# Will this change to a Trainium2 kernel pass its check?

The kernel runs 3 model parts in a row (wan, longf, mobilellm) on the 8 cores of one Trainium2 chip. It is written with Tile and Bass and kept as a source tree under src/, which a build step joins into one file. The check builds it, runs it in the instruction-level simulator with the race detector on, and compares the outputs with a reference. The source before the change passes.

## The change

~~~diff
--- a/src/wan/attention.py
+++ b/src/wan/attention.py
@@ -3,7 +3,7 @@
 from src.common.exchange import broadcast
 from src.common.lines import section
 from src.wan import config as C, memkv, mod
-HEAT = ((6, 4), (7, 4), (6, 3))
+HEAT = ((6, 0), (7, 2), (6, 3))
 REFILL = (1, "w_co0")
 def unit(kit, s, n):
     sb, (h, i) = kit.sb, divmod(n, C.TILES)
@@ -27,8 +27,11 @@
     with broadcast(kit, [mod.rows(kit, "mod_b"), *heads], kinds, patterns, late=[memkv.shared(kit)]):
         with section(kit, "wan attention") as s:
             s.claim(s.pool, sb["mod_b_row"], *(sb[f"mix{h}"] for h in range(C.HEADS)))
-            second = mod.Second(kit, s)
-            pipe = Attend(kit, s, [unit(kit, s, n) for n in range(C.HEADS * C.TILES)], "wide", lambda n: 6 + n % 2, HEAT, REFILL, step=second.step)
+            second, rest = mod.Second(kit, s), memkv.Rest(kit, s)
+            def step(n, place):
+                rest.step(n, place)
+                second.step(n, place)
+            pipe = Attend(kit, s, [unit(kit, s, n) for n in range(C.HEADS * C.TILES)], "wide", lambda n: 6 + n % 2, HEAT, REFILL, step=step)
             second.freed = pipe.freed
             pipe.run()
             s.finish(s.dve, sb["vecs"])
--- a/src/wan/memkv.py
+++ b/src/wan/memkv.py
@@ -34,17 +34,27 @@
     s.dve.after(s.act, n)
     s.dve.did(nc.vector.tensor_tensor(out=sb["mk"][:], in0=psum, in1=sb["g_ck"][:], op=ALU.mult))
     s.finish(s.dve, sb["mk"], sb["g_ck"], kit.ps[3])
-def values(kit, s, psum):
-    project(kit, s, "cv", psum)
-    s.act.after(s.pe)
-    return s.act.did(kit.nc.scalar.activation(kit.sb["memkv"][:, 3:6, :], psum.rearrange("p (a b) -> p a b", a=3), ACT.Copy))
-def turn(kit, s, psum, diag):
-    nc, sb = kit.nc, kit.sb
-    for h in range(3):
-        last = nc.tensor.matmul(psum[:, h * 128:(h + 1) * 128], lhsT=sb["mk"][:, h * 128:(h + 1) * 128], rhs=diag, start=True, stop=True)
-    s.pe.did(last)
-    s.act.after(s.pe)
-    return s.act.did(nc.scalar.activation(sb["memkv"][:, 0:3, :], psum.rearrange("p (a b) -> p a b", a=3), ACT.Copy))
+class Rest:
+    def __init__(self, kit, s):
+        self.kit, self.s = kit, s
+    def step(self, n, place):
+        kit, sb, (pe, act) = self.kit, self.kit.sb, (self.s.pe, self.s.act)
+        keys, values = kit.bank(5)[:, 0:C.G], kit.bank(4)[:, 0:C.G]
+        if (n, place) == (0, "last"):
+            for h in range(3):
+                last = kit.nc.tensor.matmul(keys[:, h * 128:(h + 1) * 128], lhsT=sb["mk"][:, h * 128:(h + 1) * 128], rhs=sb["diag_m"][:], start=True, stop=True)
+            self.turned = pe.did(last)
+            project(kit, self.s, "cv", values)
+            self.projected = pe.n
+            self.s.finish(pe, sb["mk"], sb["diag_m"], sb["x_half0"], sb["brow_g"], sb["ones_sq"])
+        if (n, place) == (1, "middle"):
+            for ready, psum, at in ((self.turned, keys, 0), (self.projected, values, 3)):
+                act.after(pe, ready)
+                act.did(kit.nc.scalar.activation(sb["memkv"][:, at:at + 3, :], psum.rearrange("p (a b) -> p a b", a=3), ACT.Copy))
+            self.emptied = act.n
+            self.s.finish(act, sb["memkv"])
+        if (n, place) == (2, "middle"):
+            pe.after(act, self.emptied)
 def shared(kit):
     flat = lambda x, dims: x[:].rearrange(f"{dims} a f -> {dims} (a f)")
     return flat(kit.sb["memkv_all"], "p r"), flat(kit.sb["memkv"], "p"), "repeat", "R p f -> S p R f"
--- a/src/wan/mod.py
+++ b/src/wan/mod.py
@@ -76,14 +76,14 @@
         self.cols, self.rows = kit.bank(6)[:, 0:24], kit.bank(7)[0:12, 0:256]
     def step(self, n, place):
         kit, sb, s = self.kit, self.kit.sb, self.s
-        if (n, place) == (0, "last"):
+        if (n, place) == (1, "middle"):
             self.summed = partial(kit, s, ["w_mod_b0", "w_mod_b1", "w_mod_b2"], lambda k, b: (k, 0, b), range(24), self.cols)
-        if (n, place) == (1, "middle"):
+        if (n, place) == (1, "last"):
             self.freed[6] = empty_cols(kit, s.dve, sb["mod_b"][:], self.cols, (s.pe, self.summed))
-        if (n, place) == (1, "last"):
+        if (n, place) == (2, "middle"):
             s.pe.after(s.dve, self.freed[6])
             self.turned = turn_cols(kit, s, sb["mod_b"][:], self.rows)
-        if (n, place) == (2, "middle"):
+        if (n, place) == (3, "middle"):
             self.freed[7] = empty_rows(kit, s.dve, sb["mod_b_row"][:], self.rows, (s.pe, self.turned))
             s.finish(s.dve, sb["mod_b"], sb["mod_b_row"])
             s.finish(s.pe, sb["cond"], sb["ident_f"])
--- a/src/wan/plan.py
+++ b/src/wan/plan.py
@@ -9,19 +9,19 @@
     ("gate_cols", [128, 24], BF, "w_o", "w_co"),
     ("mod", [128, 72], F32, "w_mod", "w_co"),
     ("mem", [128, D], BF, "w_mod", "w_qkv"), 
-    ("mk", [128, G], BF, "w_qkv", "w_qkv"), ("memkv", [128, 6, 128], BF, "w_qkv", "w_o"),
+    ("mk", [128, G], BF, "w_qkv", "w_attn"), ("memkv", [128, 6, 128], BF, "w_qkv", "w_o"),
     ("memkv_all", [128, 8, 6, 128], BF, "w_qkv", "w_cross"),
-    ("brow", [128, D], BF, "w_attn", "w_cq"), ("brow_g", [128, 768], BF, "w_mod", "w_qkv"),
+    ("brow", [128, D], BF, "w_attn", "w_cq"), ("brow_g", [128, 768], BF, "w_mod", "w_attn"),
     ("g_q", [128, G], BF, "w_mod", "w_qkv"), ("g_k", [128, G], BF, "w_mod", "w_qkv"), ("g_ck", [128, G], BF, "w_mod", "w_qkv"),
     ("g_cq", [128, D], BF, "w_attn", "w_cq"),
-    *((f"x_half{j}", [128, 2, D], BF, "w_mod", "w_q" if j else "w_qkv") for j in range(2)), *((f"ln_stat{i}", [128, 21], F32, "w_mod", "w_q") for i in range(TILES)), *((f"h_t{b}", [128, KT, 256], BF, "w_q", "w_qkv") for b in range(2)),
+    *((f"x_half{j}", [128, 2, D], BF, "w_mod", "w_q" if j else "w_attn") for j in range(2)), *((f"ln_stat{i}", [128, 21], F32, "w_mod", "w_q") for i in range(TILES)), *((f"h_t{b}", [128, KT, 256], BF, "w_q", "w_qkv") for b in range(2)),
     ("cos", [128, TILES, 64], BF, "w_mod", "w_q"), ("sin", [128, TILES, 64], BF, "w_mod", "w_q"),
     ("cos2", [128, TILES, 64, 2], BF, "w_q", "w_qkv"), ("sin2", [128, TILES, 64, 2], BF, "w_q", "w_qkv"),
     ("raw", [128, 2, G], BF, "w_q", "w_qkv"), ("rope_a", [128, 2, G], BF, "w_q", "w_qkv"), ("rope_b", [128, 2, G], BF, "w_q", "w_qkv"),
     ("rot", [128, 2, TILES, G], BF, "w_q", "w_qkv"), ("square", [128, 512], BF, "w_q", "w_cq"),
     ("ssq", [128, 9], F32, "w_q", "w_qkv"), ("sum_k_row", [4, 128], F32, "w_q", "w_qkv"), ("sum_k_rows", [32, 128], F32, "w_q", "w_qkv"), ("sum_row", [5, 128], F32, "w_qkv", "w_qkv"), ("sum_rows", [40, 128], F32, "w_qkv", "w_qkv"),
     ("rstd", [128, 9], F32, "w_qkv", "w_qkv"), ("stat", [128, 64], F32, "w_o", "w_co"),
-    ("diag_k", [128, 4, 128], BF, "w_qkv", "w_qkv"), ("diag_q", [128, 4, 128], BF, "w_qkv", "w_qkv"), ("diag4", [128, 4, 128], BF, "w_o", "w_cross"), ("diag_m", [128, 128], BF, "w_qkv", "w_qkv"),
+    ("diag_k", [128, 4, 128], BF, "w_qkv", "w_qkv"), ("diag_q", [128, 4, 128], BF, "w_qkv", "w_qkv"), ("diag4", [128, 4, 128], BF, "w_o", "w_cross"), ("diag_m", [128, 128], BF, "w_qkv", "w_attn"),
     *((f"k_{o}{h}", [128, 512], BF, "w_qkv", "w_attn") for h in range(HEADS) for o in ("own", "oth")),
     ("v_own", [128, TILES, G], BF, "w_qkv", "w_attn"), ("v_oth", [128, TILES, G], BF, "w_qkv", "w_attn"),
     *((f"q_t{h}", [128, 512], BF, "w_qkv", "w_attn") for h in range(HEADS)),
--- a/src/wan/qkv.py
+++ b/src/wan/qkv.py
@@ -183,14 +183,9 @@
             dve.did(nc.vector.tensor_scalar(out=rstd[:, 4:8], in0=rstd[:, 4:8], scalar1=C.SCALE, scalar2=None, op0=ALU.mult))
             dve.after(dve)
             ready = [diagonal(kit, s, sb["diag_q"][:, i, :], rstd[:, 4 + i:5 + i]) for i in range(C.TILES)]
-            last = diagonal(kit, s, sb["diag_m"][:], rstd[:, 8:9])
-            memkv.values(kit, s, kit.bank(6)[:, 0:C.G])
-            s.touch(act, 6)
+            diagonal(kit, s, sb["diag_m"][:], rstd[:, 8:9])
             feature_major(kit, s, QUERIES, "q_t", (3, 4, 5), sb["diag_q"], ready, (None, (act, free[2]), (act, free[3])))
-            pe.after(dve, last)
-            memkv.turn(kit, s, kit.bank(7)[:, 0:C.G], sb["diag_m"][:])
-            s.touch(act, 7)
-            s.finish(act, sb["memkv"], sb["eps6"], rstd)
+            s.finish(act, sb["eps6"], rstd)
             s.finish(dve, sb["diag_q"], sb["diag_m"], rstd)
-            s.finish(pe, sb["h_t0"], sb["h_t1"], sb["ones_sq"], sb["brow_g"], sb["x_half0"], sb["rot"], sb["sum_rows"], sb["pick"], sb["ident"], sb["mk"], sb["diag_k"], sb["diag_q"], sb["diag_m"], *kit.ps)
+            s.finish(pe, sb["h_t0"], sb["h_t1"], sb["rot"], sb["sum_rows"], sb["pick"], sb["ident"], sb["diag_k"], sb["diag_q"], *kit.ps)
 
~~~

## Review

The diff moves the memory keys and values into attention steps on banks 4 and 5, and delays the modulation steps. Starting from the hunk in src/wan/attention.py: how are Attend, the broadcast with its late argument, and the section laid out there, and which banks does the lambda give to the units?

~~~text
$ cat -n src/wan/attention.py | sed -n '1,60p'
1	from src.common.attend import Attend, Part, Unit
2	from src.common.base import ALU
3	from src.common.exchange import broadcast
4	from src.common.lines import section
5	from src.wan import config as C, memkv, mod
6	HEAT = ((6, 4), (7, 4), (6, 3))
7	REFILL = (1, "w_co0")
8	def unit(kit, s, n):
9	    sb, (h, i) = kit.sb, divmod(n, C.TILES)
10	    o = kit.bank(6 + n % 2)[:, 0:128]
11	    head = slice(h * 128, (h + 1) * 128)
12	    def store(dve):
13	        count = dve.did(dve.engine.tensor_scalar(
14	            out=sb[f"mix{h}"][:, 2 * i:2 * i + 2, :], in0=o.rearrange("p (r j) -> p r j", r=2), scalar1=sb["vecs"][:, 90 + h:91 + h], scalar2=None, op0=ALU.add))
15	        if i == C.TILES - 1:
16	            s.finish(dve, sb[f"mix{h}"])
17	        return count
18	    part = Part(
19	        q=sb[f"q_t{h}"][:, i * 128:(i + 1) * 128], keys=[sb[f"k_own{h}"][:], sb[f"k_oth{h}"][:]],
20	        values=[sb[v][:, b, head] for v in ("v_own", "v_oth") for b in range(4)], out=o,
21	    )
22	    return Unit([part], store)
23	def run(kit):
24	    sb = kit.sb
25	    heads = [(sb[f"mix_all{h}"][:], sb[f"mix{h}"][:]) for h in range(C.HEADS)]
26	    kinds, patterns = ["repeat"] + ["rearrange"] * C.HEADS, ["R p f -> S (R p) f"] + ["R p S j -> S p R j"] * C.HEADS
27	    with broadcast(kit, [mod.rows(kit, "mod_b"), *heads], kinds, patterns, late=[memkv.shared(kit)]):
28	        with section(kit, "wan attention") as s:
29	            s.claim(s.pool, sb["mod_b_row"], *(sb[f"mix{h}"] for h in range(C.HEADS)))
30	            second = mod.Second(kit, s)
31	            pipe = Attend(kit, s, [unit(kit, s, n) for n in range(C.HEADS * C.TILES)], "wide", lambda n: 6 + n % 2, HEAT, REFILL, step=second.step)
32	            second.freed = pipe.freed
33	            pipe.run()
34	            s.finish(s.dve, sb["vecs"])
35	            pipe.finish(*(sb[f"{name}{h}"] for name in ("q_t", "k_own", "k_oth") for h in range(C.HEADS)), sb["v_own"], sb["v_oth"])
~~~

Lines 10 and 31 put the outputs on banks 6 and 7, lines 27 to 31 show the broadcast with memkv.shared passed late, and Attend takes HEAT and step. Following the Attend import at line 1: which banks hold scores and transposes, and when is step called?

~~~text
$ cat -n src/common/attend.py | sed -n '85,164p'
85	        dve.did(dve.engine.reciprocal(out=self.columns(n, 2, 0, count), in_=self.columns(n, 1, 0, count)))
86	        dve.after(dve)
87	        for j in range(count):
88	            last = dve.engine.tensor_scalar(out=self.diag(n, j), in0=self.kit.sb["ident"][:], scalar1=self.columns(n, 2, j), scalar2=None, op0=ALU.mult)
89	        self.ready[n] = dve.did(last)
90	    def diag(self, n, j):
91	        return self.kit.sb["diag"][:, n % 3, j, :]
92	    def turn(self, n):
93	        pe, act, dve, u = self.s.pe, self.s.act, self.s.dve, self.units[n]
94	        pe.after(dve, self.ready[n])
95	        back = 1 if self.wide else 2
96	        if n >= back:
97	            for line, count in self.emptied[n - back]:
98	                pe.after(line, count)
99	        t, prob, ends = self.turned_at(n), self.prob(n), {}
100	        for j, part in enumerate(u.parts):
101	            for b in range(part.at, part.at + part.width, 128):
102	                last = pe.engine.matmul(t[:, b:b + 128], lhsT=prob[:, b:b + 128], rhs=self.diag(n, j), start=True, stop=True)
103	                if b == 384:
104	                    ends[512] = pe.did(last)
105	        ends[u.width] = self.turned[n] = ends.get(u.width) or pe.did(last)
106	        out = self.turns[:, n % 3, 0:u.width]
107	        shared = self.wide and (n % 3 == 1 or n == len(self.units) - 1)
108	        split = [(act, 0, 512), (dve, 512, 1024)] if shared else [(act, 0, u.width)]
109	        self.emptied[n] = []
110	        for line, lo, hi in split:
111	            if n >= 3:
112	                line.after(pe, self.mixed[n - 3])
113	            line.after(pe, ends[hi])
114	            copy = line.engine.activation(out[:, lo:hi], t[:, lo:hi], ACT.Copy) if line is act else line.engine.tensor_copy(out[:, lo:hi], t[:, lo:hi])
115	            self.emptied[n].append((line, line.did(copy)))
116	            self.s.touch(line, *((4 + lo // 512, 4 + (hi - 1) // 512) if self.wide else (3 + n % 2,)))
117	    def mix(self, n):
118	        pe, u = self.s.pe, self.units[n]
119	        bank = self.out_bank(n)
120	        if bank in self.freed:
121	            pe.after(self.s.dve, self.freed[bank])
122	        for line, count in self.emptied[n]:
123	            pe.after(line, count)
124	        for part in u.parts:
125	            for b, v in enumerate(part.values):
126	                at = part.at + 128 * b
127	                last = pe.engine.matmul(part.out, lhsT=v, rhs=self.turns[:, n % 3, at:at + 128], start=b == 0, stop=b == len(part.values) - 1)
128	        self.mixed[n] = pe.did(last)
129	    def store(self, n):
130	        dve, u, bank = self.s.dve, self.units[n], self.out_bank(n)
131	        if u.store:
132	            dve.after(self.s.pe, self.mixed[n])
133	            self.freed[bank] = u.store(dve)
134	            self.s.touch(dve, bank)
135	    def run(self):
136	        last = len(self.units) - 1
137	        for n in range(last + 5):
138	            for m in ([n] if self.back == 2 else [0, 1] if n == 0 else [n + 1]):
139	                if m <= last:
140	                    self.scores(m)
141	            if n == self.refill[0]:
142	                self.s.refill(self.s.pe, self.scored[n], self.refill[1])
143	            if n < len(self.heat):
144	                warm(self.kit, self.s, *self.heat[n])
145	            if 0 <= n - 1 <= last:
146	                self.exp(n - 1)
147	            if 0 <= n - 2 <= last:
148	                self.diagonal(n - 2)
149	            if 0 <= n - 4 <= last:
150	                self.store(n - 4)
151	            if n <= last:
152	                self.top(n)
153	            self.step(n, "middle")
154	            if 0 <= n - 2 <= last:
155	                self.turn(n - 2)
156	            if 0 <= n - 3 <= last:
157	                self.mix(n - 3)
158	            self.step(n, "last")
159	    def finish(self, *read):
160	        kit, s = self.kit, self.s
161	        s.finish(s.dve, kit.sb["att_stat"], kit.sb["diag"], kit.sb["ident"], self.turns)
162	        s.finish(s.act, self.probs, self.turns)
163	        s.finish(s.pe, self.probs, kit.sb["ident"], self.turns, *[kit.sb["heat"]] * bool(self.heat), *read)
~~~

Lines 99 to 105 put turned data on PSUM, and lines 108 to 116 copy it out of banks 4 and 5 in the wide case; lines 143 to 158 run warm before step middle, with turn(0) after step middle of n=2. Hazards: the warm of bank 6 at n=2 against DVE still emptying cols; a warm count of 0; keys and values against turn(0); queue order. What do the constructor, scores, exp and top in this file wait for?

~~~text
$ cat -n src/common/attend.py | sed -n '1,80p'
1	from src.common.base import ACT, ALU, AX
2	from src.common.warm import warm
3	class Part:
4	    def __init__(self, q, keys, values, out, masks=()):
5	        self.q, self.keys, self.values, self.out, self.masks = q, keys, values, out, masks
6	        self.width = 128 * len(values)
7	class Unit:
8	    def __init__(self, parts, store, ready=None):
9	        self.parts, self.store, self.ready, at = parts, store, ready, 0
10	        for part in parts:
11	            part.at, part.cut = at, slice(at, at + part.width)
12	            at += part.width
13	        self.width = at
14	def columns_of(k):
15	    return k.shape[1] if len(k.shape) == 2 else k.shape[1] * k.shape[2]
16	class Attend:
17	    def __init__(self, kit, s, units, tag, out_bank, heat=(), refill=(None, None), banks=(0, 1, 2), step=None):
18	        wide = tag == "wide"
19	        self.banks, self.step = banks, step or (lambda n, place: None)
20	        self.back = 2 if wide else len(banks)
21	        self.refill = refill
22	        self.kit, self.s, self.units, self.wide, self.out_bank, self.heat = kit, s, units, wide, out_bank, heat
23	        self.probs, self.turns = kit.sb[f"prob_{tag}"], kit.sb[f"prob_t_{tag}"]
24	        self.scored, self.topped, self.exped, self.ready, self.turned, self.emptied, self.mixed = ({} for _ in range(7))
25	        self.freed = {}
26	    def score_banks(self, n):
27	        return (2 * (n % 2), 2 * (n % 2) + 1) if self.wide else (self.banks[n % self.back],)
28	    def scores_at(self, n):
29	        return self.kit.pair(n % 2) if self.wide else self.kit.bank(self.banks[n % self.back])
30	    def turned_at(self, n):
31	        return self.kit.pair(2) if self.wide else self.kit.bank(3 + n % 2)
32	    def scores(self, n):
33	        pe, u = self.s.pe, self.units[n]
34	        if u.ready:
35	            pe.after(*u.ready())
36	        if n >= self.back:
37	            pe.after(self.s.act, self.exped[n - self.back])
38	        for part in u.parts:
39	            if part.at:
40	                pe.after(pe, pe.did(last))
41	            p, at = self.scores_at(n)[:, part.cut], 0
42	            for k in part.keys:
43	                width = columns_of(k)
44	                masks = [(b, m) for b, m in part.masks if at <= 128 * b < at + width]
45	                last = pe.engine.matmul(p[:, at:at + width], lhsT=part.q, rhs=k, start=True, stop=not masks)
46	                for j, (b, m) in enumerate(masks):
47	                    last = pe.engine.matmul(p[:, 128 * b:128 * b + 128], lhsT=self.kit.sb["ident"][:], rhs=self.kit.sb[m][:], start=False, stop=j == len(masks) - 1)
48	                at += width
49	        self.scored[n] = pe.did(last)
50	    def columns(self, n, what, j=0, count=1):
51	        at = 6 * (n % 4) + 2 * what + j
52	        return self.kit.sb["att_stat"][:, at:at + count]
53	    def top(self, n):
54	        dve, u = self.s.dve, self.units[n]
55	        dve.after(self.s.pe, self.scored[n])
56	        if n >= 4:
57	            dve.after(self.s.act, self.exped[n - 4])
58	        p, parts = self.scores_at(n), u.parts
59	        if len(parts) == 2 and parts[0].width == parts[1].width:
60	            last = dve.engine.tensor_reduce(out=self.columns(n, 0, 0, 2), in_=p[:, 0:u.width].rearrange("p (a b) -> p a b", a=2), axis=AX.X, op=ALU.max, negate=True)
61	        else:
62	            for j, part in enumerate(parts):
63	                last = dve.engine.tensor_reduce(out=self.columns(n, 0, j), in_=p[:, part.cut], axis=AX.X, op=ALU.max, negate=True)
64	        self.topped[n] = dve.did(last)
65	        self.s.touch(dve, *self.score_banks(n))
66	    def exp(self, n):
67	        act, u = self.s.act, self.units[n]
68	        act.after(self.s.dve, self.topped[n])
69	        if n >= 3:
70	            act.after(self.s.pe, self.turned[n - 3])
71	        if n >= 4:
72	            act.after(self.s.dve, self.ready[n - 4])
73	        for j, part in enumerate(u.parts):
74	            last = act.engine.activation(self.prob(n)[:, part.cut], self.scores_at(n)[:, part.cut], ACT.Exp, bias=self.columns(n, 0, j), accum_out=self.columns(n, 1, j))
75	        self.exped[n] = act.did(last)
76	        self.s.touch(act, *self.score_banks(n))
77	    def prob(self, n):
78	        return self.probs[:, n % 3, 0:self.units[n].width]
79	    def diagonal(self, n):
80	        dve = self.s.dve
~~~

The loop at lines 143 to 144 of src/common/attend.py passes each HEAT pair to warm, and the diff changes those pairs. Where is warm defined and called in the source tree, and which file must be read to see what a count of 0 does and what bank it writes?

~~~text
$ grep -rnE 'warm\b|heat\b' src
src/wan/norm.py:5:from src.common.warm import warm
src/wan/norm.py:64:        warm(kit, s, 0, 16)
src/wan/norm.py:99:        s.finish(s.pe, sb["x_half0"], sb["x_half1"], sb["ident"], sb["ident_f"], sb["halves"], sb["mod_a_rows"], sb["heat"])
src/wan/cross.py:3:from src.common.warm import warm
src/wan/cross.py:88:        warm(kit, s, 2, 6)
src/wan/cross.py:96:        warm(kit, s, 5, 4)
src/wan/cross.py:118:        s.finish(s.pe, sb["memkv_all"], sb["p2"], sb["p2_t"], sb["heat"], *(sb[f"q2_t{c}"] for c in range(3)), *(sb[f"cmix{c}"] for c in range(3)), *kit.ps)
src/wan/cross_output.py:5:from src.common.warm import warm
src/wan/cross_output.py:30:            warm(kit, s, 2, 4)
src/wan/cross_output.py:65:            s.finish(pe, *(sb[f"cmix{c}"] for c in range(3)), sb["x2_h"], sb["ident"], sb["heat"], *kit.ps)
src/mobilellm/project.py:2:from src.common.warm import warm
src/mobilellm/project.py:63:        warm(self.kit, self.s, 5, 5)
src/common/warm.py:1:def warm(kit, s, bank, count):
src/common/warm.py:3:        kit.nc.tensor.matmul(kit.bank(bank), lhsT=kit.sb["ident"][:], rhs=kit.sb["heat"][:], start=True, stop=True)
src/common/consts.py:6:    ("eps6", [128, 1], F32), ("eps5", [128, 1], F32), ("pick_k", [32, 4], F32), ("pick", [40, 5], F32), ("halves", [96, 24], F32), ("heat", [128, 512], BF), ("lower", [128, 128], BF), ("upper", [128, 128], BF),
src/common/consts.py:29:        fills = (("heat", 0.5), ("ident", 1.0), ("ident_f", 1.0), ("lower", 0.0), ("upper", 0.0), ("ones_sq", 1.0), ("eps6", 1e-6), ("eps5", 1e-5))
src/common/consts.py:38:        for name in ("ones_sq", "heat", "eps6", "eps5"):
src/common/attend.py:2:from src.common.warm import warm
src/common/attend.py:17:    def __init__(self, kit, s, units, tag, out_bank, heat=(), refill=(None, None), banks=(0, 1, 2), step=None):
src/common/attend.py:22:        self.kit, self.s, self.units, self.wide, self.out_bank, self.heat = kit, s, units, wide, out_bank, heat
src/common/attend.py:143:            if n < len(self.heat):
src/common/attend.py:144:                warm(self.kit, self.s, *self.heat[n])
src/common/attend.py:163:        s.finish(s.pe, self.probs, kit.sb["ident"], self.turns, *[kit.sb["heat"]] * bool(self.heat), *read)
~~~

The wide case has back 2, so lines 36 to 37 give scores(2) a wait on exped[0] of ACT; none on DVE emptying cols appears there. The grep put warm in src/common/warm.py with a matmul into kit.bank(bank). Does a count of 0 issue anything, and has warm a wait of its own?

~~~text
$ cat -n src/common/warm.py | sed -n '1,10p'
1	def warm(kit, s, bank, count):
2	    for _ in range(count):
3	        kit.nc.tensor.matmul(kit.bank(bank), lhsT=kit.sb["ident"][:], rhs=kit.sb["heat"][:], start=True, stop=True)
~~~

Following kit.bank and kit.pair, used in the diff and at line 29 of src/common/attend.py, and the section and its lines: where are bank, pair, section, after, did, claim, touch, finish and refill defined in the common sources?

~~~text
$ grep -rnE 'def (bank|pair|section|after|did|claim|touch|finish|refill)\b|class ' src/common
src/common/base.py:17:class Kit:
src/common/base.py:21:    def bank(self, b):
src/common/base.py:23:    def pair(self, p):
src/common/arena.py:48:class Arena:
src/common/lines.py:2:class Line:
src/common/lines.py:5:    def did(self, inst, by=1):
src/common/lines.py:9:    def after(self, line, n=None):
src/common/lines.py:11:class Section:
src/common/lines.py:17:    def finish(self, line, *tensors, n=None):
src/common/lines.py:19:    def claim(self, line, *tensors):
src/common/lines.py:21:    def touch(self, line, *banks):
src/common/lines.py:48:    def refill(self, line=None, n=None, upto=None, pace=None):
src/common/lines.py:83:def section(kit, name):
src/common/stream.py:4:class Load:
src/common/stream.py:21:class Stream:
src/common/attend.py:3:class Part:
src/common/attend.py:7:class Unit:
src/common/attend.py:16:class Attend:
src/common/attend.py:159:    def finish(self, *read):
~~~

The diff also delays mod.Second: its first three steps by one place, the last by two. Starting from that hunk in src/wan/mod.py: which PE instructions write cols in bank 6 and rows in bank 7, and which DVE instructions read them, behind which waits?

~~~text
$ cat -n src/wan/mod.py | sed -n '15,92p'
15	    views = {}
16	    for b in blocks:
17	        for k in range(3):
18	            i, j, at = where(k, b)
19	            views[i] = views.get(i) or s.weights(names[i])
20	            w = views[i][:, j, at * 128:at * 128 + 128]
21	            last = kit.nc.tensor.matmul(psum[:, b:b + 1], lhsT=w, rhs=kit.sb["cond"][:, k:k + 1], start=k == 0, stop=k == 2)
22	    n = s.pe.did(last)
23	    for name in names:
24	        s.drop(name, hold=True)
25	    return n
26	def empty_cols(kit, line, cols, psum, n):
27	    line.after(*n)
28	    return line.did(line.engine.tensor_copy(cols, psum) if line.engine is kit.nc.vector else line.engine.activation(cols, psum, ACT.Copy))
29	def turn_cols(kit, s, cols, psum):
30	    for i in range(cols.shape[1] // 12):
31	        last = kit.nc.tensor.transpose(psum[:, 128 * i:128 * i + 128], cols[:, 12 * i:12 * i + 12], kit.sb["ident_f"][:])
32	    return s.pe.did(last)
33	def empty_rows(kit, line, rows, psum, n):
34	    return empty_cols(kit, line, rows, psum.rearrange("p (a f) -> p a f", a=rows.shape[1]), n)
35	def add_up(kit, s, rows, psum):
36	    return s.pe.did(kit.nc.tensor.matmul(psum, lhsT=rows, rhs=kit.sb["halves"][:], start=True, stop=True))
37	def condition(kit, s):
38	    nc, sb, (pe, act), cond = kit.nc, kit.sb, (s.pe, s.act), kit.bank(7)[:, 0:3]
39	    for k in range(3):
40	        last = nc.tensor.matmul(cond[:, k:k + 1], lhsT=sb["cond_row"][0:1, k * 128:k * 128 + 128], rhs=sb["ones_sq"][0:1, 0:1], start=True, stop=True)
41	    act.after(pe, pe.did(last))
42	    act.did(nc.scalar.activation(sb["cond"][:], cond, ACT.Silu))
43	    s.finish(act, kit.ps[3])
44	    s.finish(pe, sb["cond_row"], sb["ones_sq"])
45	def vectors(kit, s):
46	    nc, sb, vecs = kit.nc, kit.sb, kit.bank16(6)[:, 0:93]
47	    s.dve.after(s.pe, s.pe.did(nc.tensor.transpose(vecs, sb["vec_rows"][:, :], sb["ident"][0:93, 0:93])))
48	    s.dve.did(nc.vector.tensor_copy(sb["vecs"][:], vecs))
49	    s.dve.after(s.dve)
50	    s.dve.did(nc.vector.tensor_scalar(out=sb["vecs"][:, 12:24], in0=sb["vecs"][:, 12:24], scalar1=1.0, scalar2=None, op0=ALU.add))
51	    s.finish(s.dve, sb["vecs"], kit.ps[3])
52	    s.finish(s.pe, sb["vec_rows"], sb["ident"])
53	def first(kit, s):
54	    sb, (pe, act) = kit.sb, (s.pe, s.act)
55	    cols, rows = kit.bank(5)[:, 0:12], kit.bank(4)[0:12, 0:128]
56	    pe.after(act, 1)
57	    summed = partial(kit, s, ["w_mod_a0", "w_mod_a1"], lambda k, b: (k // 2, k % 2, b), range(12), cols)
58	    pe.after(act, empty_cols(kit, act, sb["mod_a"][:], cols, (pe, summed)))
59	    empty_rows(kit, act, sb["mod_a_row"][:], rows, (pe, turn_cols(kit, s, sb["mod_a"][:], rows)))
60	    s.finish(act, sb["mod_a"], sb["mod_a_row"], kit.ps[2])
61	    s.finish(pe, sb["cond"], sb["ident_f"])
62	def rows(kit, name):
63	    flat = lambda x: x[:].rearrange("p a f -> p (a f)")
64	    return flat(kit.sb[f"{name}_rows"]), flat(kit.sb[f"{name}_row"])
65	def spread_first(kit):
66	    return gather(kit, [rows(kit, "mod_a")], "R p f -> S (R p) f")
67	def apply_first(kit, s, psum):
68	    nc, sb = kit.nc, kit.sb
69	    nc.tensor.matmul(psum, lhsT=sb["mod_a_rows"][:, 0, :], rhs=sb["halves"][:], start=True, stop=False)
70	    s.act.after(s.pe, s.pe.did(nc.tensor.matmul(psum, lhsT=sb["ident_f"][:], rhs=sb["vecs"][:, 0:24], start=False, stop=True)))
71	    s.finish(s.pe, sb["vecs"])
72	    return s.act.did(nc.scalar.activation(sb["mod"][:, 0:24], psum, ACT.Copy))
73	class Second:
74	    def __init__(self, kit, s):
75	        self.kit, self.s, self.freed = kit, s, {}
76	        self.cols, self.rows = kit.bank(6)[:, 0:24], kit.bank(7)[0:12, 0:256]
77	    def step(self, n, place):
78	        kit, sb, s = self.kit, self.kit.sb, self.s
79	        if (n, place) == (0, "last"):
80	            self.summed = partial(kit, s, ["w_mod_b0", "w_mod_b1", "w_mod_b2"], lambda k, b: (k, 0, b), range(24), self.cols)
81	        if (n, place) == (1, "middle"):
82	            self.freed[6] = empty_cols(kit, s.dve, sb["mod_b"][:], self.cols, (s.pe, self.summed))
83	        if (n, place) == (1, "last"):
84	            s.pe.after(s.dve, self.freed[6])
85	            self.turned = turn_cols(kit, s, sb["mod_b"][:], self.rows)
86	        if (n, place) == (2, "middle"):
87	            self.freed[7] = empty_rows(kit, s.dve, sb["mod_b_row"][:], self.rows, (s.pe, self.turned))
88	            s.finish(s.dve, sb["mod_b"], sb["mod_b_row"])
89	            s.finish(s.pe, sb["cond"], sb["ident_f"])
90	def sums(kit, s):
91	    nc, sb, psum, dve = kit.nc, kit.sb, kit.bank(0)[:, 0:48], s.dve
92	    for i in range(2):
~~~

Line 3 of src/common/warm.py overwrites the full bank without a wait, and a count of 0 issues nothing. In the diff, cols is read at n=1 last and PE waits for that at n=2 middle. Second hazard: refill at n=1 comes before partial drops w_mod_b0 to w_mod_b2. What do after, refill, drop and weights do?

~~~text
$ cat -n src/common/lines.py | sed -n '1,80p'
1	from contextlib import contextmanager
2	class Line:
3	    def __init__(self, engine, sem):
4	        self.engine, self.sem, self.n = engine, sem, 0
5	    def did(self, inst, by=1):
6	        inst.then_inc(self.sem, by)
7	        self.n += by
8	        return self.n
9	    def after(self, line, n=None):
10	        self.engine.wait_ge(line.sem, line.n if n is None else n)
11	class Section:
12	    def __init__(self, kit):
13	        nc, sem = kit.nc, kit.sems
14	        self.kit, self.done, self.loaded, self.read, self.groups, self.touched, self.recent = kit, {}, {}, {}, {}, {}, []
15	        self.pe, self.dve, self.act = Line(nc.tensor, sem["pe"]), Line(nc.vector, sem["dve"]), Line(nc.scalar, sem["act"])
16	        self.pool, self.sp = Line(nc.gpsimd, sem["pool"]), Line(nc.sync, sem["sp"])
17	    def finish(self, line, *tensors, n=None):
18	        self.done.setdefault((line.sem, line.n if n is None else n), []).extend(t[:] for t in tensors)
19	    def claim(self, line, *tensors):
20	        line.engine.clobber_nop([line.engine.lower_ap(t[:]) for t in tensors])
21	    def touch(self, line, *banks):
22	        for bank in banks:
23	            self.touched[line.sem, bank // 2] = line.n
24	    def load(self, group, tensor, parts, engine=None, reads=()):
25	        engine = engine or self.kit.nc.sync
26	        sem = self.kit.sems[group]
27	        entry = self.groups.setdefault(group, [sem, 0, []])
28	        for dst, src in parts:
29	            engine.dma_start(out=dst, in_=src).then_inc(sem, 16)
30	            entry[1] += 16
31	        entry[2] += [tensor, *reads]
32	    def arrived(self, line, group):
33	        line.engine.wait_ge(*self.groups[group][:2])
34	    def weights(self, name, line=None):
35	        stream = self.kit.stream
36	        slot = stream.slot(name)
37	        if slot in self.loaded:
38	            (line or self.pe).engine.wait_ge(stream.sems[slot], self.loaded[slot])
39	        return stream.get(name)
40	    def drop(self, name, line=None, n=None, hold=False):
41	        stream, line = self.kit.stream, line or self.pe
42	        self.read[stream.slot(name)] = (line, line.n if n is None else n)
43	        stream.release(name)
44	        if not hold:
45	            self.refill()
46	    def release(self, name):
47	        self.kit.stream.release(name)
48	    def refill(self, line=None, n=None, upto=None, pace=None):
49	        stream = self.kit.stream
50	        if line:
51	            self.sp.after(line, n)
52	        while (slot := stream.free(upto)) is not None:
53	            if slot in self.read:
54	                self.sp.after(*self.read[slot])
55	            if pace and len(self.recent) >= pace:
56	                self.sp.engine.wait_ge(*self.recent[-pace])
57	            self.loaded[slot] = stream.issue(self.loaded.get(slot, 0))
58	            self.recent.append((stream.sems[slot], self.loaded[slot]))
59	    def prefetch(self, count, engine=None):
60	        stream = self.kit.stream
61	        for _ in range(count):
62	            slot = stream.free(None)
63	            self.loaded[slot] = stream.issue(engine=engine)
64	    def keep(self, *names, line=None):
65	        stream, line = self.kit.stream, line or self.pe
66	        for name in names:
67	            self.read[stream.slot(name)] = (line, line.n)
68	    def close(self):
69	        stream = self.kit.stream
70	        for slot, (line, n) in self.read.items():
71	            if slot not in self.loaded:
72	                self.finish(line, stream.slots[slot], n=n)
73	        for (sem, pair), n in self.touched.items():
74	            self.done.setdefault((sem, n), []).append(self.kit.ps[pair][:])
75	        for line in (self.pe, self.dve, self.act, self.pool, self.sp):
76	            if line.n:
77	                self.done.setdefault((line.sem, line.n), [])
78	        for sem, n, tensors in self.groups.values():
79	            self.done.setdefault((sem, n), []).extend(t[:] for t in tensors)
80	        for slot, n in self.loaded.items():
~~~

The grep put bank at line 21 and pair at line 23 of src/common/base.py. Do bank and pair map number 6 and pair 2 to fixed PSUM bytes, so that warm, cols and the turned tiles meet as their numbers say?

~~~text
$ cat -n src/common/base.py | sed -n '10,50p'
10	HEADS_FROM = 2
11	SIZE = {BF: 2, F32: 4, U8: 1}
12	def nbytes(shape, dtype):
13	    n = SIZE[dtype]
14	    for d in shape[1:]:
15	        n *= d
16	    return n
17	class Kit:
18	    def __init__(self, tc, ins, outs):
19	        self.tc, self.nc, self.ins, self.outs = tc, tc.nc, ins, outs
20	        self.sb, self.stream, self.turn, self.collected = None, None, 0, 0
21	    def bank(self, b):
22	        return self.ps[b // 2][:, (b % 2) * 512:(b % 2) * 512 + 512]
23	    def pair(self, p):
24	        return self.ps[p][:, :]
25	    def bank16(self, b):
26	        return self.bank(b).bitcast(BF)
27	def head_group(pid):
28	    return (pid + 6 - HEADS_FROM) % 6
29	def ds(start, size):
30	    return bass.ds(start, size)
~~~

The refill at line 142 of src/common/attend.py names w_co0 and the diff moves partial, which holds and drops w_mod_b0 to w_mod_b2. The earlier grep listed class Stream in src/common/stream.py. How does the stream pick a slot and which drops must come before the load?

~~~text
$ cat -n src/common/stream.py | sed -n '1,80p'
1	from src.common.arena import RING_SLOTS, SLOT_BYTES
2	PIECE, WHOLE = 512, None
3	LONG = 1537
4	class Load:
5	    def __init__(self, name, shape, parts, piece=PIECE):
6	        size = 2
7	        for d in shape:
8	            size *= d
9	        assert size <= SLOT_BYTES, (name, size)
10	        self.name, self.shape, self.parts, self.piece = name, shape, parts, piece
11	def pieces(dst, src, piece):
12	    n = dst.shape[-1]
13	    parts = -(-n // (piece or n))
14	    if parts == 1 or n % parts or n >= LONG:
15	        return [(dst, src)]
16	    size = n // parts
17	    at = (slice(None),) * (len(dst.shape) - 1)
18	    return [(dst[(*at, slice(i * size, (i + 1) * size))], src[(*at, slice(i * size, (i + 1) * size))]) for i in range(parts)]
19	def block(name, src, shape, piece=PIECE):
20	    return Load(name, shape, lambda view: [(view, src)], piece)
21	class Stream:
22	    def __init__(self, kit, loads):
23	        self.nc, self.slots, self.loads = kit.nc, kit.sb.ring, loads
24	        self.at = {load.name: i for i, load in enumerate(loads)}
25	        assert len(self.at) == len(loads)
26	        self.issued, self.released = 0, 0
27	        self.sems = [kit.tc.alloc_semaphore(f"slot{i}") for i in range(RING_SLOTS)]
28	    def view(self, i):
29	        load = self.loads[i]
30	        n = 1
31	        for d in load.shape:
32	            n *= d
33	        flat = self.slots[i % RING_SLOTS][:, 0:n]
34	        dims = " ".join(f"d{j}" for j in range(len(load.shape)))
35	        return flat.rearrange(f"p ({dims}) -> p {dims}", **{f"d{j}": d for j, d in enumerate(load.shape)})
36	    def issue(self, count=0, engine=None):
37	        i = self.issued
38	        load = self.loads[i]
39	        for dst, src in (piece for pair in load.parts(self.view(i)) for piece in pieces(*pair, load.piece)):
40	            (engine or self.nc.sync).dma_start(out=dst, in_=src).then_inc(self.sems[i % RING_SLOTS], 16)
41	            count += 16
42	        self.issued += 1
43	        return count
44	    def slot(self, name):
45	        return self.at[name] % RING_SLOTS
46	    def free(self, upto):
47	        ready = self.issued < min(self.at[upto] if upto else len(self.loads), self.released + RING_SLOTS)
48	        return self.issued % RING_SLOTS if ready else None
49	    def release(self, name):
50	        assert self.at[name] == self.released, (name, self.loads[self.released].name)
51	        self.released += 1
52	    def get(self, name):
53	        i = self.at[name]
54	        assert self.released <= i < self.issued, (name, i, self.released, self.issued)
55	        return self.view(i)
~~~

The lines show after as an immediate wait_ge, a refill that issues just what was released before, and release in list order; bank 6 is fixed bytes of ps[3]. Does the move of cv and w_mod_b fit the load list, and who refills the held slots before the next weights?

~~~text
$ grep -rnE 'w_mod_b|w_cv|w_ck|w_co0|"c[vk]"|refill|\.drop\(|\.weights\(|prefetch|RING_SLOTS|block\(' src/wan
src/wan/down.py:10:            rows = block(m)
src/wan/down.py:15:    matmuls(kit, s, 1, 1, [kit.bank(4)[:, 0:384]], [s.weights("w_down1_0")], ((0, 0, AHEAD),))
src/wan/down.py:23:            views = [s.weights(f"w_down{half}_{i}") for i in range(5)]
src/wan/down.py:38:        self.views = [s.weights(name) for name in self.names]
src/wan/down.py:64:            self.s.drop(name, hold=True)
src/wan/norm.py:44:            s.prefetch(1)
src/wan/norm.py:47:            s.prefetch(2)
src/wan/norm.py:53:            bias.load_gains(kit, s, "load_c", ("q", "ck"))
src/wan/norm.py:70:        s.refill(s.act, ready, "w_o2")
src/wan/query.py:17:    w.drop()
src/wan/cross.py:115:        s.keep("w_co0", "w_co1")
src/wan/config.py:11:    **{f"wan_w_{n}": (None, GROUPED) for n in ("q", "k", "v", "ck", "cv")},
src/wan/output.py:7:def block(kit, k):
src/wan/output.py:12:    w = Wide(kit, s, "o", PARTS, ORDER, lambda k: block(kit, k))
src/wan/output.py:24:    w.drop(hold=True)
src/wan/output.py:25:    s.refill(pe, begun)
src/wan/cross_output.py:17:    w.drop(True)
src/wan/mod.py:19:            views[i] = views.get(i) or s.weights(names[i])
src/wan/mod.py:24:        s.drop(name, hold=True)
src/wan/mod.py:80:            self.summed = partial(kit, s, ["w_mod_b0", "w_mod_b1", "w_mod_b2"], lambda k, b: (k, 0, b), range(24), self.cols)
src/wan/wide.py:16:            self.views[j // 2] = self.s.weights(f"w_{self.name}{j // 2}")
src/wan/wide.py:29:            self.s.drop(f"w_{self.name}{i}", hold=hold)
src/wan/up.py:6:def block(m):
src/wan/up.py:18:                views[b, k // per] = s.weights(f"w_up{b}_{k // per}")
src/wan/up.py:21:            p = kit.bank(m % 8)[block(m), 128 * t:128 * t + 128]
src/wan/up.py:42:                s.refill(pe, n)
src/wan/up.py:44:            rows = block(m)
src/wan/up.py:48:                    s.drop(f"w_up{m // 8}_{i}", hold=m > 7)
src/wan/attention.py:7:REFILL = (1, "w_co0")
src/wan/weights.py:9:        return [block(f"w_{name}{i}", rows(w, 6 * i, 6), (6, G)) for i in range(2)]
src/wan/weights.py:11:    first = [block(f"w_mod_a{k // 2}", rows(w_mod[:, ds(kit.pid_act % 2 * D, D)], k, n), (n, D), WHOLE) for k, n in ((0, 2), (2, 1))]
src/wan/weights.py:12:    rest = [block(f"w_mod_b{k}", rows(w_mod[:, ds(kit.pid_sp % 2 * (2 * D) + 3072, 2 * D)], k, 1), (1, 2 * D)) for k in range(3)]
src/wan/weights.py:13:    out += first + grouped("k") + grouped("q") + grouped("ck") + grouped("v") + grouped("cv") + rest
src/wan/weights.py:15:    out += [block(f"w_o{i}", w_o[:, i % 2 * 2:i % 2 * 2 + 2, i // 2, :], (2, D), WHOLE) for i in range(6)]
src/wan/weights.py:17:        out += [block(f"w_{name}{i}", rows(ins[f"wan_w_{name}"], 2 * i, 2), (2, D), WHOLE) for i in range(6)]
src/wan/weights.py:19:        out += [block(f"w_up{b}_{i}", rows(ins["wan_w_up"], per * i, per)[:, :, c:c + n], (per, n), WHOLE) for i in range(KT // per)]
src/wan/weights.py:23:        out += [block(f"w_down{half}_{i}", rows(w, 4 * i, 4)[:, :, cols], (4, HALF), WHOLE) for i in range(4)]
src/wan/memkv.py:10:        w = s.weights(f"w_{name}{i}")
src/wan/memkv.py:14:        s.drop(f"w_{name}{i}", hold=True)
src/wan/memkv.py:29:    project(kit, s, "ck", psum)
(44 lines in all)
~~~

The load list at src/wan/weights.py lines 11 to 15 has cv, then rest, then w_o0 to w_o5, so the release order holds; the output refill stands after its drop. Does the slot count admit w_o5 with w_mod_b still held?

~~~text
$ grep -rnE 'RING_SLOTS|SLOT_BYTES' src/common/arena.py
3:RING_SLOTS, SLOT_BYTES = 20, 6144
53:            nc.alloc_sbuf_tensor_at(f"ring{i}", [128, SLOT_BYTES // 2], BF, offset=base + i * SLOT_BYTES)
54:            for i in range(RING_SLOTS)
56:        at, self.of, named = RING_SLOTS * SLOT_BYTES, {}, {r[0]: r for r in rows}
~~~

RING_SLOTS is 20 in src/common/arena.py, and src/wan/weights.py line 15 adds six w_o blocks right after three w_mod_b blocks: with those three held, w_o5 is the ninth load beyond the released ones, inside 20. The slot count thus does not block w_o5. Left decisive is bank 6: does the detector see the warm at n=2 write it while DVE may still read cols?

## Verdict

1. The change turns memkv in attention on banks 4 and 5, moves mod.Second later, and sets HEAT to (6, 0), (7, 2), (6, 3).
2. Before: partial wrote cols (bank 6) at n=0 last, DVE copied at n=1 middle, and PE waited for freed[6] at n=1 last. The three matmuls of warm(6, 3) at n=2 (src/common/attend.py lines 143-144) followed that wait.
3. Now: partial runs at n=1 middle, the DVE copy at n=1 last, and the PE wait at n=2 middle, line 153, after warm at line 144. Warm has no wait (src/common/warm.py lines 1-3) and writes the full bank. scores(2) waits for exped[0] of ACT, which needs topped[0] only; that precedes the DVE copy and does not order it. The overwrite races with the copy of cols. This weighs most and likely fires.
4. Bank 7: warm(7, 2) at n=1 precedes turn_cols at n=2 on PE; mix(1) at n=4 waits for freed[7]. Closed.
5. Banks 4 and 5: turn(0) at n=2 follows pe.after(act, emptied) in step middle. Closed.
6. Weights: cv precedes rest in the list, releases keep the order, and 20 slots admit w_o5. Closed.
7. Open: the SBUF lifetimes in src/wan/plan.py, the late broadcast against the later memkv write, and the first writes to banks 4 and 5. Nothing read shows a fault there; these stay open and weigh less than step 3.

Forecast: data race.

## The check

~~~text
tile_stack_wan_longf_mobilellm.py: 49 modules, 2753 lines
E   concourse.bass_interp.WorkerRaceCondition: Worker process crashed during simulation: 1 (exit code 1), 2 (exit code 1), 3 (exit code 1), 4 (exit code 1), 5 (exit code 1), 6 (exit code 1), 7 (exit code 1), 8 (exit code 1)
E   Worker 1 raised bass_rust.PsumBankConflict: PSUM bank conflict (core 0): PE WRITE(ps3) and the earlier DVE READ(ps3) both use PSUM bank 6, partitions 0-31, and nothing orders them: the earlier instruction is DVE instruction #97 and engine PE is only synchronized with DVE instructions through #95. Two engines may not access one 2048-byte PSUM bank within the same 32-partition quadrant at the same time, reads included and whether or not their bytes overlap (here partitions 0-127 on DVE and 0-127 on PE): the bank is one single-ported RAM per partition and the hardware does not arbitrate. On trn2 the NEFF runs to completion and NRT reports TRAINIUM_NC_ERROR_TYPE_PSUM_COLLISION (NRT_EXEC_COMPLETED_WITH_ERR, code 1004), a colliding read can return corrupted data and a colliding Activation or DVE write is mostly dropped; measured for every pairing of a PE write, an Activation read or write and a DVE read or write in one block, clean across quadrants and across banks. Order the two with a semaphore wait, or put them on different banks. (neuron-cc's scheduler fences such pairs, in a pass 
E   Prior Instruction I-1781 : DVE TensorCopy wait:S[pe]>=74 out=[dt.float32@timed_kernel/mod_b_300_set:[[24, 128], [1, 24]]] in=[dt.float32@ps3_set:[[1024, 128], [1, 24]]]  update:S[dve]++1 layer=timed_kernel
E   Current Instruction I-1785 :  PE Matmult out=[dt.float32@ps3_set:[[1024, 128], [1, 512]]] in=[dt.bfloat16@timed_kernel/heat_140_set:[[512, 128], [1, 512]], dt.bfloat16@timed_kernel/ident_142_set:[[128, 128], [1, 128]]] start_tensor_calc=True stop_tensor_calc=True tile_size=(128, 128) tile_position=(0, 0)  layer=timed_kernel
E   Prior READ AP: PhysicalAccessPattern(ap=[[1024, 128], [1, 24]], offset=0, dtype=dt.float32, dynamic_ap_info=None, memref='ps3', memsetref='ps3_set', shape_register=None, bass_ap=None)
E   Current WRITE AP: PhysicalAccessPattern(ap=[[1024, 128], [1, 512]], offset=0, dtype=dt.float32, dynamic_ap_info=None, memref='ps3', memsetref='ps3_set', shape_register=None, bass_ap=None)
E   Prior Instruction Traceback:
E     File "test_sim_stack_wan_longf_mobilellm.py", line 1161, in test_tile_stack_wan_longf_mobilellm
E       _rtest()
E     File "test_sim_stack_wan_longf_mobilellm.py", line 867, in test_tile_stack_wan_longf_mobilellm
E       _ret = tile_stack_wan_longf_mobilellm_kernel(tc, ins, outs)
E     File "src/main.py:7, in tile_stack_wan_longf_mobilellm_kernel
E       schedule__run(tc, ins, outs)
E     File "src/schedule.py:95, in schedule__run
E       schedule__wan_layer(kit, y0)
E     File "src/schedule.py:42, in schedule__wan_layer
E       wan_attention__run(kit)
E     File "src/wan/attention.py:36, in wan_attention__run
E       pipe.run()
E     File "src/common/attend.py:158, in run
E       self.step(n, "last")
E     File "src/wan/attention.py:33, in step
E       second.step(n, place)
E     File "src/wan/mod.py:82, in step
E       self.freed[6] = wan_mod__empty_cols(kit, s.dve, sb["mod_b"][:], self.cols, (s.pe, self.summed))
E     File "src/wan/mod.py:28, in wan_mod__empty_cols
E       return line.did(line.engine.tensor_copy(cols, psum) if line.engine is kit.nc.vector else line.engine.activation(cols, psum, common_base__ACT.Copy))
E   Current Instruction Traceback:
E     File "test_sim_stack_wan_longf_mobilellm.py", line 1161, in test_tile_stack_wan_longf_mobilellm
E       _rtest()
E     File "test_sim_stack_wan_longf_mobilellm.py", line 867, in test_tile_stack_wan_longf_mobilellm
E       _ret = tile_stack_wan_longf_mobilellm_kernel(tc, ins, outs)
E     File "src/main.py:7, in tile_stack_wan_longf_mobilellm_kernel
E       schedule__run(tc, ins, outs)
E     File "src/schedule.py:95, in schedule__run
E       schedule__wan_layer(kit, y0)
E     File "src/schedule.py:42, in schedule__wan_layer
E       wan_attention__run(kit)
E     File "src/wan/attention.py:36, in wan_attention__run
E       pipe.run()
...
E       common_warm__warm(self.kit, self.s, *self.heat[n])
E     File "src/common/warm.py:3, in common_warm__warm
E       kit.nc.tensor.matmul(kit.bank(bank), lhsT=kit.sb["ident"][:], rhs=kit.sb["heat"][:], start=True, stop=True)
E   (The other workers' errors are in this exception's `raised`, and on stderr.)
1 failed
~~~

## Finding the cause

The check confirmed the hazard of step 3: the warm on PE meets the DVE copy of cols in bank 6. At n=2, no DVE read of bank 7 has been issued by this section yet, since rows is copied at n=3 middle. Does sending the third warm to bank 7 clear the conflict, and does anything else then show?

The message names a PE write and an earlier DVE read of PSUM bank 6 that nothing orders. The DVE read is the TensorCopy of src/wan/mod.py line 28, called from step (1, last); the PE write is the matmul of src/common/warm.py line 3. The changed Second.step copies cols at n=1 last and makes PE wait for freed[6] at n=2 middle, while Attend.run calls warm with the third HEAT pair, (6, 3), at n=2 before step middle. PE knows DVE through its wait on exped[0], and the copy comes later. Before the change, PE waited for freed[6] at n=1 last, ahead of this warm. The shift of the cols copy and of PE's wait for it by one place, with bank 6 kept in HEAT, set it off. Bank 7 is written by PE alone until rows is copied at n=3 middle.

~~~diff
--- a/src/wan/attention.py
+++ b/src/wan/attention.py
@@ -3,7 +3,7 @@
 from src.common.exchange import broadcast
 from src.common.lines import section
 from src.wan import config as C, memkv, mod
-HEAT = ((6, 0), (7, 2), (6, 3))
+HEAT = ((6, 0), (7, 2), (7, 3))
 REFILL = (1, "w_co0")
 def unit(kit, s, n):
     sb, (h, i) = kit.sb, divmod(n, C.TILES)
~~~

The conflict on bank 6 should go away, and the kernel likely passes, since turn_cols follows the warm of bank 7 on PE itself and its rows are read at n=3. The lifetimes in src/wan/plan.py and the late broadcast were not followed, so a second fault there stays possible.

~~~text
tile_stack_wan_longf_mobilellm.py: 49 modules, 2753 lines
Relative error of output 0 in the simulator: 2.553e-03
Relative error of output 1 in the simulator: 5.177e-03
Relative error of output 2 in the simulator: 6.204e-03
1 passed
~~~

## Why

In the changed src/wan/mod.py, DVE copies cols out of PSUM bank 6 at n=1 last, and PE waits for freed[6] at n=2 middle. Attend.run in src/common/attend.py calls warm before step middle, so the pair (6, 3) let PE matmuls write bank 6 with nothing ordering them after that copy. The wait of scores(2) on exped[0] does not cover it. The first run stopped with PsumBankConflict on bank 6, naming the DVE TensorCopy and the PE Matmult. With (6, 3) changed to (7, 3) and nothing else, the kernel passed.

In the source before the change and in the version that passed, no warm wrote bank 6 between the DVE copy of cols and PE's wait for it; in the version that failed, one did.

Read before the verdict: src/wan/attention.py:1-60, src/common/attend.py:85-164, src/common/attend.py:1-80, src/common/warm.py:1-10, src/wan/mod.py:15-92, src/common/lines.py:1-80, src/common/base.py:10-50, src/common/stream.py:1-80.
